# Will this change to a Trainium2 kernel pass its check?

The kernel runs 3 model parts in a row (glmedge, zamba, falcon3) on the 8 cores of one Trainium2 chip. It is written with Tile and Bass and kept as a source tree under src/, which a build step joins into one file. The check builds it, runs it in the instruction-level simulator with the race detector on, and compares the outputs with a reference. The source before the change passes.

## The change

~~~diff
--- a/src/glmedge/plan.py
+++ b/src/glmedge/plan.py
@@ -12,6 +12,7 @@
 V, K_T, Q_T = Place("temp_b", 3840, 256, TILES), Place("temp_b", 4608), Place("temp_b", 5376, 512, 2)
 PROBS, PROBS_T, MIXED = Place("temp_b", 6400, 1536, 2), Place("temp_b", 9472, 1536, 2), Place("temp_b", 12544, 512, TILES)
 SILU, HID, HID_T = Place("temp_a", 0, 768, 2), Place("temp_a", 1536, 768, 2), Place("temp_a", 3072, 1536, 2)
+AT_ONCE = 10
 class Glmedge:
     def __init__(self, k):
         self.k, self.w = k, k.of(NAME)
@@ -54,7 +55,10 @@
         k, w = self.k, self.w
         for tile, piece in self.wo.loads(w["w_o"]):
             k.stream.load(tile, piece)
-        for tile, piece in in_turn(self.gate.loads(w["w_gate"]), self.up.loads(w["w_up"])):
-            k.stream.load(tile, piece, run=2 * HIDDEN)
+        for n, (tile, piece) in enumerate(in_turn(self.gate.loads(w["w_gate"]), self.up.loads(w["w_up"]))):
+            if n < AT_ONCE:
+                k.stream.load(tile, piece, run=2 * HIDDEN)
+            else:
+                k.stream.add("gate and up", tile, piece, run=2 * HIDDEN)
         self.down.add("down", w["w_down"])
 
--- a/src/schedule.py
+++ b/src/schedule.py
@@ -44,6 +44,7 @@
     loom = k.loom
     first, second = Side(mlp.factor(k, g, 0)), Side(mlp.factor(k, g, 1))
     loom.until(lambda: first.done, first, last)
+    k.stream.need("gate and up")
     loom.weave(mlp.gate_up(k, g, 0, (0, 1)), second, last)
     k.read_rank()
     z.load_weights()
@@ -69,6 +70,7 @@
         yield wait
         if i in g.turned:
             break
+    yield 6000 if i else 2000
     yield from inproj.factors(k, z, i)
     yield 1000
     yield from end
@@ -98,13 +100,14 @@
         loom.weave(inproj.project_steps_and_states(k, z, i), *filter(None, [before]), *rest)
         first = Side(chain.decays_and_links(k, z, i))
         k.stream.need("values")
-        loom.weave(inproj.project_values(k, z, i), *filter(None, [before]), first, *rest)
+        loom.weave(inproj.project_values(k, z, i, (0, 1)), *filter(None, [before]), first, *rest)
         if before:
             loom.until(lambda: before.done, before, first, *rest)
             k.stream.need("out")
             loom.weave(out.project_out(k, z, i - 1), first, *rest)
             ends.append(Side(first_output() if i == 1 else zamba_finish.finish(k, z, i - 1, g.x2[i - 1])))
             rest = sides + ends
+        loom.weave(inproj.project_values(k, z, i, (2, 3)), first, *rest)
         before = Side(chain.values_and_mix(k, z, i))
         k.stream.need("gate")
         loom.weave(inproj.project_gate(k, z, i), first, before, *rest)
--- a/src/zamba/finish.py
+++ b/src/zamba/finish.py
@@ -1,12 +1,12 @@
 from src.common.exchange import sums
 from src.common.norms import rstd_of_parts
 from src.common.residual import X3, add_parts
-from src.common.types import ALU, BF16, OWN, P, TILES
+from src.common.types import ALU, BF16, OWN, P
 from src.zamba.config import ALL_CHANNELS, EPS
 def finish(k, z, i, x2):
     nc = k.nc
     yield k.exchange.left(("a", i))
-    total = yield from add_parts(k, k.exchange.a[i][:], on_pe=i == TILES - 1)
+    total = yield from add_parts(k, k.exchange.a[i][:], on_pe=i != 1)
     factor = z.stat(3)
     rstd_of_parts(k, factor[:], sums(k.exchange.a[i][:]), ALL_CHANNELS, EPS)
     x3 = z.x3[i] = k.arena.tile(X3, [P, OWN], BF16, "x3", i)
--- a/src/zamba/inproj.py
+++ b/src/zamba/inproj.py
@@ -33,15 +33,16 @@
         k.stream.mark = nc.tensor.matmul(bank[:, :P], z.wbc[:, n, :], k.exchange.operand(i, n), start=n == 0, stop=n == KT - 1)
         yield P
     to_tokens(k, z, i, z.row[i], slice(TILES_U - 1, TILES_U))
-def project_values(k, z, i):
+def project_values(k, z, i, tiles):
     bank = z.u_bank[i][0]
-    for m in range(TILES_U - 1):
+    for m in tiles:
         for n in range(KT):
             w = z.wval[n, m * P : m * P + P]
             to = bank[:, m * P : m * P + P]
             k.stream.mark = k.nc.tensor.matmul(to, w, k.exchange.operand(i, n), start=n == 0, stop=n == KT - 1)
             yield P
-    to_tokens(k, z, i, z.row[i], slice(0, TILES_U - 1))
+    if m == TILES_U - 2:
+        to_tokens(k, z, i, z.row[i], slice(0, TILES_U - 1))
 def project_gate(k, z, i):
     bank, _ = k.arena.pair("z")
     for n in range(KT):
~~~

## Review

The diff splits project_values into two weaves in src/schedule.py, adds a need for "gate and up", and adds a yield of 6000 or 2000. This read of src/schedule.py is to find out which steps stand between the two halves on the loom, and which sides run beside them.

~~~text
$ cat -n src/schedule.py | sed -n '36,115p'
36	    loom.until(lambda: norm.done and attend[2].done, norm, attend[2])
37	    def last_tile():
38	        yield k.exchange.left(("a", 2))
39	        yield from wo.attention_out(k, g, 2, side=True)
40	        yield from wo.second_norm(k, g, 2)
41	        yield from mlp.factor(k, g, 2)
42	    return Side(last_tile())
43	def mlp_part(k, g, z, f, last):
44	    loom = k.loom
45	    first, second = Side(mlp.factor(k, g, 0)), Side(mlp.factor(k, g, 1))
46	    loom.until(lambda: first.done, first, last)
47	    loom.weave(mlp.gate_up(k, g, 0, (0, 1)), second, last)
48	    k.read_rank()
49	    z.load_weights()
50	    loom.until(lambda: last.done and second.done, second, last)
51	    z.make_constants()
52	    f.make_constants()
53	    sides, keys_0 = [], Side(keys.turn_keys(k, f, 0), 8000)
54	    for i in range(3):
55	        if i < 2:
56	            loom.weave(mlp.gate_up(k, g, i + 1, (0,)), keys_0, *sides)
57	        k.stream.need("down")
58	        loom.weave(mlp.turn_hidden(k, g, i, 0))
59	        loom.weave(mlp.turn_hidden(k, g, i, 1))
60	        loom.weave(mlp.down(k, g, i), *sides)
61	        sides.append(Side(finished(k, g, z, i), 3000 if i < 2 else 0))
62	        if i < 2:
63	            loom.weave(mlp.gate_up(k, g, i + 1, (1,)), keys_0, *sides)
64	    drain(keys_0)
65	    return sides
66	def finished(k, g, z, i):
67	    end = glmedge_finish.finish(k, g, i)
68	    for wait in end:
69	        yield wait
70	        if i in g.turned:
71	            break
72	    yield from inproj.factors(k, z, i)
73	    yield 1000
74	    yield from end
75	def zamba_part(k, g, z, f, sides):
76	    loom = k.loom
77	    z.start()
78	    turned = Side(keys.turn_keys(k, f, 1))
79	    ends, before = [turned], None
80	    def first_output():
81	        end = zamba_finish.finish(k, z, 0, g.x2[0])
82	        for wait in end:
83	            if 0 in z.x3:
84	                break
85	            yield wait
86	        yield 3000
87	        while not turned.done:
88	            yield 500
89	        decode = falcon3_chain.decode(k, f, z.x3[0])
90	        yield next(decode)
91	        yield next(decode)
92	        yield from end
93	        yield from decode
94	    for i in range(3):
95	        loom.until(lambda: i in z.row, *sides, *ends)
96	        rest = sides + ends
97	        k.stream.need("states")
98	        loom.weave(inproj.project_steps_and_states(k, z, i), *filter(None, [before]), *rest)
99	        first = Side(chain.decays_and_links(k, z, i))
100	        k.stream.need("values")
101	        loom.weave(inproj.project_values(k, z, i), *filter(None, [before]), first, *rest)
102	        if before:
103	            loom.until(lambda: before.done, before, first, *rest)
104	            k.stream.need("out")
105	            loom.weave(out.project_out(k, z, i - 1), first, *rest)
106	            ends.append(Side(first_output() if i == 1 else zamba_finish.finish(k, z, i - 1, g.x2[i - 1])))
107	            rest = sides + ends
108	        before = Side(chain.values_and_mix(k, z, i))
109	        k.stream.need("gate")
110	        loom.weave(inproj.project_gate(k, z, i), first, before, *rest)
111	        loom.until(lambda: first.done, first, before, *rest)
112	    loom.until(lambda: before.done, before, *ends)
113	    loom.weave(out.project_out(k, z, 2), *ends)
114	    ends.append(Side(zamba_finish.finish(k, z, 2, g.x2[2])))
115	    loom.until(lambda: all(side.done for side in sides + ends), *sides, *ends)
~~~

The first read showed out.project_out for i - 1 at line 105 and the until at line 103 now standing between the two halves of project_values, with sides first and rest beside them. This read of src/zamba/inproj.py, named in the diff, is to find where u_bank is taken and released and what to_tokens reads and writes.

~~~text
$ cat -n src/zamba/inproj.py | sed -n '1,75p'
1	from src.common.exchange import sums
2	from src.common.norms import rstd_of_parts
3	from src.common.types import ALU, BF16, F32, KT, P, WIDTH
4	from src.zamba.config import CHANNELS, EPS, HEADS, TAPS
5	from src.zamba.plan import DIAGONAL, FACTOR_ROW, SILU_Z, TILES_U
6	def factors(k, z, i):
7	    nc = k.nc
8	    factor = z.factor[i] = z.stat(i)
9	    rstd_of_parts(k, factor[:], sums(k.exchange.b[i][:]), WIDTH, EPS)
10	    diagonal = k.arena.tile(DIAGONAL, [P, 2, P], BF16, "diagonal", i)
11	    nc.vector.tensor_scalar_mul(diagonal[:, 0, :], k.consts.ident[:], factor[:])
12	    nc.vector.scalar_tensor_tensor(diagonal[:, 1, :], k.consts.ident[:], factor[:], diagonal[:, 0, :], ALU.mult, ALU.subtract)
13	    yield 1500
14	    bank = k.arena.single("factor_row")
15	    for part in range(2):
16	        nc.tensor.matmul(bank[:, :P], k.consts.ones[:], diagonal[:, part, :], start=part == 0, stop=part == 1)
17	    z.row[i] = k.arena.tile(FACTOR_ROW, [P, P], F32, "factor_row", i)
18	    nc.scalar.copy(z.row[i][:], bank[:, :P])
19	def to_tokens(k, z, i, row, tiles):
20	    count = tiles.stop - tiles.start
21	    raw = z.u_bank[i][tiles.start // (TILES_U - 1)][:, : count * P].rearrange("p (m f) -> p m f", m=count)
22	    out = z.u[:, tiles, TAPS - 1 + i * P : TAPS - 1 + i * P + P]
23	    k.nc.vector.tensor_tensor(out, raw, row[:].unsqueeze(1).to_broadcast([P, count, P]), ALU.mult)
24	def project_steps_and_states(k, z, i):
25	    nc = k.nc
26	    z.u_bank[i] = k.arena.pair("u")
27	    bank = z.u_bank[i][1]
28	    z.steps[i] = bank[:, P : P + HEADS]
29	    for n in range(KT):
30	        k.stream.mark = nc.tensor.matmul(z.steps[i], k.exchange.operand(i, n), z.wdt[:, n, :], start=n == 0, stop=n == KT - 1)
31	        yield 50
32	    for n in range(KT):
33	        k.stream.mark = nc.tensor.matmul(bank[:, :P], z.wbc[:, n, :], k.exchange.operand(i, n), start=n == 0, stop=n == KT - 1)
34	        yield P
35	    to_tokens(k, z, i, z.row[i], slice(TILES_U - 1, TILES_U))
36	def project_values(k, z, i):
37	    bank = z.u_bank[i][0]
38	    for m in range(TILES_U - 1):
39	        for n in range(KT):
40	            w = z.wval[n, m * P : m * P + P]
41	            to = bank[:, m * P : m * P + P]
42	            k.stream.mark = k.nc.tensor.matmul(to, w, k.exchange.operand(i, n), start=n == 0, stop=n == KT - 1)
43	            yield P
44	    to_tokens(k, z, i, z.row[i], slice(0, TILES_U - 1))
45	def project_gate(k, z, i):
46	    bank, _ = k.arena.pair("z")
47	    for n in range(KT):
48	        to = bank[:, :CHANNELS]
49	        k.stream.mark = k.nc.tensor.matmul(to, k.exchange.operand(i, n), z.wz[n], start=n == 0, stop=n == KT - 1)
50	        yield CHANNELS
51	    z.silu_z[i] = k.arena.tile(SILU_Z, [P, CHANNELS], BF16, "silu_z", i)
52	    k.tables.silu(z.silu_z[i][:], bank[:, :CHANNELS], scale=z.factor[i][:])
~~~

Lines 26, 37 and 44 showed u_bank[i] taken by k.arena.pair at line 26, and its bank 0 filled by project_values and last read by to_tokens at line 44; no release was printed. This read of src/common/arena.py, found by the name k.arena, is to find how pairs and singles rotate and what frees a bank.

~~~text
$ cat -n src/common/arena.py | sed -n '1,75p'
1	from typing import NamedTuple
2	from concourse.bass import MemoryType
3	from src.common.types import BF16, F32, P
4	REGIONS = {
5	    "gate_up": 49152,
6	    "down": 24576,
7	    "qkv": 16384,
8	    "wo": 8192,
9	    "zin": 37120,
10	    "ring_a": 3 * 4128,
11	    "ring_b": 3 * 4128,
12	    "small_x": 1024,
13	    "const": 4288,
14	    "resid": 6784,
15	    "partial": 2 * 4128,
16	    "temp_a": 9216,
17	    "temp_b": 23072,
18	}
19	BANK = 2048
20	class Place(NamedTuple):
21	    region: str
22	    offset: int
23	    size: int = 0
24	    copies: int = 1
25	    def at(self, i):
26	        return START[self.region] + self.offset + (i % self.copies) * self.size
27	def starts():
28	    at, out = 0, {}
29	    for name, size in REGIONS.items():
30	        assert size % 32 == 0, name
31	        out[name] = at
32	        at += size
33	    return out
34	START = starts()
35	class Arena:
36	    MAIN, SIDE, SINGLE = (0, 2), (4,), (6, 7)
37	    def __init__(self, tc, stack):
38	        self.sbuf = stack.enter_context(tc.sbuf_pool(name="arena", bufs=1))
39	        self.psum = stack.enter_context(tc.psum_pool(name="banks", bufs=1))
40	        self.turn = {self.MAIN: 0, self.SIDE: 0, self.SINGLE: 0}
41	    def tile(self, place, shape, dtype, name, i=0):
42	        width = 4 if dtype == F32 else 2
43	        for n in shape[1:]:
44	            width *= n
45	        end = place.offset + (place.size * place.copies if place.size else width)
46	        assert end <= REGIONS[place.region] and (not place.size or width <= place.size), (name, end, width)
47	        return self.sbuf.tile(list(shape), dtype, name=f"{name}_{i}", offset=place.at(i))
48	    def _banks(self, name, slots, size, dtype):
49	        self.turn[slots] += 1
50	        at = slots[(self.turn[slots] - 1) % len(slots)] * BANK
51	        return self.psum.tile([P, size // (4 if dtype == F32 else 2)], dtype, name=name, offset=at)
52	    def pair(self, name):
53	        self.turn[self.MAIN] += 1
54	        at = self.MAIN[(self.turn[self.MAIN] - 1) % len(self.MAIN)]
55	        return [self.psum.tile([P, 512], F32, name=f"{name}_{n}", offset=(at + n) * BANK) for n in range(2)]
56	    def wide(self, name):
57	        return self._banks(name, self.SIDE, 2 * BANK, F32)
58	    def single(self, name, dtype=F32):
59	        return self._banks(name, self.SINGLE, BANK, dtype)
~~~

Lines 36 and 52 to 55 showed that pair alternates between banks 0 and 1 and banks 2 and 3 by a bare turn count, so a second pair taken between the halves lands on u_bank[i]. This read of src/zamba/out.py, called at line 105 of src/schedule.py, asks how many pairs project_out takes.

~~~text
$ cat -n src/zamba/out.py | sed -n '1,45p'
1	from src.common.exchange import sums
2	from src.common.norms import sum_squares
3	from src.common.residual import PARTIAL
4	from src.common.transposes import turn
5	from src.common.types import ALU, BF16, CORES, OWN, P
6	from src.zamba.plan import MIX_T
7	def turn_gated(k, z, i):
8	    nc = k.nc
9	    gated, square = z.gated[i], z.stat(3)
10	    bank = k.arena.single("mix_t", BF16)[:].rearrange("p (n f) -> p n f", n=8)
11	    turn(nc, k.consts, bank, [gated[:, m * P : m * P + P] for m in range(4)])
12	    mix_t = z.mix_t[i] = k.arena.tile(MIX_T, [P, 4, P], BF16, "mix_t", i)
13	    nc.vector.tensor_tensor(mix_t[:], bank[:, :4, :], k.vectors["g_o"].unsqueeze(2).to_broadcast([P, 4, P]), ALU.mult)
14	    partial = z.partial = k.arena.tile(PARTIAL, [P, CORES, OWN + 2], BF16, "zpartial", i)
15	    sum_squares(nc, square[:], gated[:].rearrange("p (s c) -> p s c", s=2), partial[:, :2, :OWN])
16	    nc.vector.tensor_copy(sums(partial[:]), square[:].unsqueeze(1).to_broadcast([P, CORES, 1]))
17	def project_out(k, z, i):
18	    nc, partial, mix_t = k.nc, z.partial, z.mix_t[i]
19	    for half in range(2):
20	        for c, (bank, copy) in enumerate(zip(k.arena.pair("zout"), (nc.scalar.copy, nc.vector.tensor_copy))):
21	            first = half * 1024 + c * 512
22	            for m in range(4):
23	                w = z.wo[m, slice(first, first + 512)]
24	                k.stream.mark = nc.tensor.matmul(bank[:], mix_t[:, m, :], w, start=m == 0, stop=m == 3)
25	                yield 512
26	            copy(partial[:, first // OWN : first // OWN + 2, :OWN], bank[:].rearrange("p (s c) -> p s c", s=2))
27	    k.exchange.scatter(("a", i), k.exchange.a[i][:], partial[:])
~~~

Lines 19 and 20 of src/zamba/out.py gave two pairs per project_out, one per half, so the second likely falls on u_bank[i] unless another taker shifts the turn. This grep over src asks who else takes a pair, and which lines use the u_bank, steps and need names.

~~~text
$ grep -rnE '\.pair\(|u_bank|z\.steps|stream\.(need|add)\(' src
src/schedule.py:57:        k.stream.need("down")
src/schedule.py:97:        k.stream.need("states")
src/schedule.py:100:        k.stream.need("values")
src/schedule.py:104:            k.stream.need("out")
src/schedule.py:109:        k.stream.need("gate")
src/common/stream.py:50:            self.k.stream.add(label, tile, piece)
src/zamba/inproj.py:21:    raw = z.u_bank[i][tiles.start // (TILES_U - 1)][:, : count * P].rearrange("p (m f) -> p m f", m=count)
src/zamba/inproj.py:26:    z.u_bank[i] = k.arena.pair("u")
src/zamba/inproj.py:27:    bank = z.u_bank[i][1]
src/zamba/inproj.py:28:    z.steps[i] = bank[:, P : P + HEADS]
src/zamba/inproj.py:30:        k.stream.mark = nc.tensor.matmul(z.steps[i], k.exchange.operand(i, n), z.wdt[:, n, :], start=n == 0, stop=n == KT - 1)
src/zamba/inproj.py:37:    bank = z.u_bank[i][0]
src/zamba/inproj.py:46:    bank, _ = k.arena.pair("z")
src/zamba/decay.py:7:    nc.vector.scalar_tensor_tensor(x[:], z.steps[i], z.factor[i][:], z.bias, ALU.mult, ALU.add)
src/zamba/plan.py:20:        self.fade, self.decays, self.cross, self.row, self.steps, self.u_bank, self.val_t, self.gated, self.mix_t = {}, {}, {}, {}, {}, {}, {}, {}, {}
src/zamba/plan.py:32:        v.pair("g_a_zamba", w["g_a"])
src/zamba/out.py:20:        for c, (bank, copy) in enumerate(zip(k.arena.pair("zout"), (nc.scalar.copy, nc.vector.tensor_copy))):
src/glmedge/mlp.py:15:    banks = [k.arena.pair("gate_up") for _ in halves]
src/glmedge/mlp.py:40:        for c, (bank, copy) in enumerate(zip(k.arena.pair("down"), (nc.scalar.copy, nc.vector.tensor_copy))):
src/glmedge/plan.py:49:        self.k.vectors.pair("g_m", self.w["g_m"])
src/glmedge/wo.py:5:    bank = k.arena.wide("wo") if side else k.arena.pair("wo")[0]
src/glmedge/qkv.py:5:    bank, _ = k.arena.pair("qkv")
src/falcon3/chain.py:15:    k.stream.need("falcon3 qkv")
src/falcon3/chain.py:26:    k.stream.need("falcon3 values")
src/falcon3/chain.py:29:    k.stream.need("falcon3 out")
src/falcon3/plan.py:23:        v.pair("g_a_falcon", w["g_a"])
src/falcon3/plan.py:54:            k.stream.add("falcon3 values", tile, *((tile[:, b, :], source[:, b, :]) for b in range(4)))
~~~

The list gave arena.pair takers in inproj.py, out.py, mlp.py, wo.py and qkv.py, none in decay or falcon3, so between the halves only zout takes pairs and its half 1 returns to u_bank[i]. This grep over lib/concourse asks where a tile placed by offset over an older one is released.

~~~text
$ grep -rnE 'offset: int|offset=offset|overlap|released|stale|use.after' lib/concourse
(library or docs, not printed)
~~~

The grep pointed to lib/concourse/tile_rust.pyi lines 75, 101 and 128, where release flags and an offset argument are declared, without saying when an older tile is released. This read of that file asks what placing a tile by offset over a live one does to later accesses of the older tile.

~~~text
$ cat -n lib/concourse/tile_rust.pyi | sed -n '66,144p'
(library or docs, not printed)
~~~

Lines 111 to 129 of tile_rust.pyi gave only the signature with offset, not what happens to the older tile. This grep over docs asks for the rule on tiles placed by offset, on older tiles that are overwritten, and on what the build or the simulator reports then.

~~~text
$ grep -rnE 'offset=|placed|overlap|release|older tile|now another|unwritten|[Dd]eadlock|later access' docs
(library or docs, not printed)
~~~

The grep pointed to docs/SKILL.md lines 167 and 169, which name the Tile page programming-models/02-tile.md for pool.tile with an offset and for compile deadlocks, but gave no rule. This grep over that page asks which lines state what happens when an older offset tile is used after a newer one.

~~~text
$ grep -rnE 'offset=N|offset=|same bytes|Deadlock|older tile|old tile' docs/trainium-docs/programming-models/02-tile.md
(library or docs, not printed)
~~~

The page answered at line 48 that a tile's first write waits for the last use of earlier tiles on its bytes, and at line 206, for a manual_schedule region, that the compile stops when a pool slot needed by one instruction is freed only by a later one on the same engine. This grep over src asks whether the kernel keeps the written order on PE, and where stream.load, add and need, touched by the diff, are defined.

~~~text
$ grep -rnE 'manual_schedule|high_priority|TileContext|def (need|add|load|pump|weave|until|add_parts|drain)\b|on_pe' src
src/schedule.py:118:    with k.tc.manual_schedule(engines=ENGINES):
src/common/stream.py:13:    def load(self, tile, *pieces, run=RUN):
src/common/stream.py:20:    def add(self, label, tile, *pieces, run=RUN):
src/common/stream.py:31:    def need(self, label):
src/common/stream.py:48:    def add(self, label, source):
src/common/weave.py:10:    def drain(self):
src/common/weave.py:14:def drain(*sides):
src/common/weave.py:24:    def weave(self, main, *sides):
src/common/weave.py:29:    def until(self, ready, *sides):
src/common/vectors.py:30:    def load(self):
src/common/residual.py:9:def add_parts(k, parts, on_pe):
src/common/residual.py:10:    if on_pe:
src/build.py:158:def load(name):
src/zamba/finish.py:9:    total = yield from add_parts(k, k.exchange.a[i][:], on_pe=i == TILES - 1)
src/glmedge/finish.py:6:    total = yield from add_parts(k, k.exchange.a[i][:], on_pe=i == TILES - 1)
~~~

Line 118 of src/schedule.py opens tc.manual_schedule with engines=ENGINES, which keeps the written order where ENGINES says so; stream.py holds load, add and need. This read of schedule.py asks which parts run inside that block.

~~~text
$ cat -n src/schedule.py | sed -n '116,135p'
116	def run(k):
117	    g, z, f = Glmedge(k), Zamba(k), Falcon3(k)
118	    with k.tc.manual_schedule(engines=ENGINES):
119	        loads(k, g, z, f)
120	        sides = mlp_part(k, g, z, f, attention_part(k, g))
121	        f.load_weights()
122	        falcon3_rope.spread_zero(k, f)
123	        zamba_part(k, g, z, f, sides)
~~~

Lines 118 to 123 of schedule.py put loads, mlp_part and zamba_part inside manual_schedule, while the engines it fixes come from ENGINES, not yet shown. This grep over src asks whether ENGINES contains PE, and what the label of stream.add and need does, for the new "gate and up" entry of the diff.

~~~text
$ grep -rnE 'ENGINES|EngineType|\blabel\b|self\.mark|stream\.mark' src
src/schedule.py:9:ENGINES = {getattr(mybir.EngineType, name) for name in ("PE", "Activation", "DVE", "Pool", "SP")}
src/schedule.py:118:    with k.tc.manual_schedule(engines=ENGINES):
src/common/stream.py:12:        self.mark = None
src/common/stream.py:20:    def add(self, label, tile, *pieces, run=RUN):
src/common/stream.py:21:        self.queue.append((label, tile, pieces, run))
src/common/stream.py:25:        if self.mark:
src/common/stream.py:26:            self.k.tc.add_manual_dep(section, self.mark.ins.name, BEHIND, reason="the stream follows PE")
src/common/stream.py:31:    def need(self, label):
src/common/stream.py:32:        while any(one[0] == label for one in self.queue):
src/common/stream.py:48:    def add(self, label, source):
src/common/stream.py:50:            self.k.stream.add(label, tile, piece)
src/common/root.py:20:        for arm in self.k.tc.SwitchCoreId([mybir.EngineType.Pool], n=NODE):
src/common/root.py:26:        for arm in self.k.tc.SwitchCoreId([mybir.EngineType.SP], n=NODE):
src/zamba/inproj.py:30:        k.stream.mark = nc.tensor.matmul(z.steps[i], k.exchange.operand(i, n), z.wdt[:, n, :], start=n == 0, stop=n == KT - 1)
src/zamba/inproj.py:33:        k.stream.mark = nc.tensor.matmul(bank[:, :P], z.wbc[:, n, :], k.exchange.operand(i, n), start=n == 0, stop=n == KT - 1)
src/zamba/inproj.py:42:            k.stream.mark = k.nc.tensor.matmul(to, w, k.exchange.operand(i, n), start=n == 0, stop=n == KT - 1)
src/zamba/inproj.py:49:        k.stream.mark = k.nc.tensor.matmul(to, k.exchange.operand(i, n), z.wz[n], start=n == 0, stop=n == KT - 1)
src/zamba/out.py:24:                k.stream.mark = nc.tensor.matmul(bank[:], mix_t[:, m, :], w, start=m == 0, stop=m == 3)
src/glmedge/mlp.py:21:                k.stream.mark = nc.tensor.matmul(to[:, :HALF], x, w[n, at], start=n == 0, stop=n == KT - 1)
src/glmedge/mlp.py:44:                k.stream.mark = nc.tensor.matmul(bank[:], g.hid_t[i][:, m, :], w, start=m == 0, stop=m == BLOCKS - 1)
src/glmedge/wo.py:8:        k.stream.mark = nc.tensor.matmul(bank[:, :OWN], mixed, g.wo[n], start=n == 0, stop=n == KT - 1)
src/glmedge/qkv.py:10:            k.stream.mark = nc.tensor.matmul(bank[:, at], x, w[n], start=first, stop=last, skip_group_check=True)
~~~

Line 9 of src/schedule.py answers that PE and DVE are in ENGINES, so line 118 keeps their written order; stream.py lines 21 and 32 show add queueing under a label and need looping until none is left. This verdict asks whether the wait of zout half 1 on u_bank stops the build.

## Verdict

1. The change puts out.project_out(k, z, i - 1) between values (0, 1) and (2, 3). It also queues part of gate and up, adds a yield and sets on_pe for tile 0 of zamba.
2. Before, inproj.py line 44 was the last use of u_bank[i][0], written before project_out took a bank.
3. arena.py lines 36 and 52 to 55 alternate pairs between banks 0, 1 and 2, 3. The list of .pair( calls in src shows no other taker between the halves: decay, falcon3 and both finishes have none. At i = 1, u takes one pair; out.py lines 19 and 20 take the other for half 0 and u's pair for half 1.
4. The Tile page says a first write to an offset tile waits for the last use of older tiles on its bytes. The last use of u_bank[1][0] is now to_tokens after values (2, 3), and those matmuls are written after zout half 1.
5. schedule.py lines 9 and 118 fix the written order on PE and DVE. The first matmul of half 1 waits for later PE matmuls and for to_tokens behind them: a cycle, which weighs most. For a manual_schedule region, the page names a close case as a stop of the compile: an instruction needs a pool slot, and nothing frees it but an instruction written later for that same engine.
6. Still open: how Stream.add issues loads for "gate and up", the PE path of add_parts on exchange.a[0], and the yield's effect on side order. Each was not read through and weighs less than the cycle.

Forecast: deadlock.

## The check

~~~text
tile_stack_glmedge_zamba_falcon3.py: 47 modules, 1499 lines
E   concourse.bass_interp.DeadlockException: Deadlock detected!
E   Tile zout_0_2327 (needed by I-2329, InstMatmult from src/zamba/out.py:24) is waiting for a slot of tag 'offset=4096 bytes=2048 bufs=1 align_bytes=32' of pool 'banks' (bufs=1); all of that tag's slots are held by u_0_2128.
E   If the tiles on a line above must be live at the same time, raise bufs= for their tag or give some of them another tag.
E   If tiles on the same bytes must be live at the same time, give one of them other bytes, for example with offset= or a larger ring window.
Core 0 deadlocked waiting for tile slot zout_0_2327 (space=PSUM, bytes=262144, tag=Some("offset=4096 bytes=2048 bufs=1 align_bytes=32_banks_98")) in I-2329
(cores stuck: [0]; every core's waits and its program are in check.log)
1 failed
~~~

## Finding the cause

The run answered that the build stops: zout_0 at offset 4096, written at src/zamba/out.py line 24, waits for a slot that u_0 holds. Since decays_and_links runs beside the halves, this read of src/zamba/chain.py, named by chain in src/schedule.py, asks which u rows its sides use.

~~~text
$ cat -n src/zamba/chain.py | sed -n '1,75p'
1	from src.zamba.conv import convolve_states, convolve_values
2	from src.zamba.decay import fades, step_sizes
3	from src.zamba.link import links
4	from src.zamba.mix import mix, values_by_token
5	from src.zamba.out import turn_gated
6	def decays_and_links(k, z, i):
7	    steps = step_sizes(k, z, i)
8	    yield 4500
9	    fades(k, z, i, steps)
10	    yield 1000
11	    convolve_states(k, z, i)
12	    yield 2500
13	    links(k, z, i)
14	def values_and_mix(k, z, i):
15	    yield 1200
16	    convolve_values(k, z, i)
17	    yield 1500
18	    with_dt = values_by_token(k, z, i)
19	    yield 1200
20	    while i not in z.silu_z:
21	        yield 300
22	    mix(k, z, i, with_dt)
23	    yield 2000
24	    turn_gated(k, z, i)
~~~

Lines 6 to 24 showed decays_and_links calling convolve_states and links, and convolve_values only in values_and_mix, which for the same i starts after both halves; banks were not shown. This read of src/common/residual.py, found by add_parts in the earlier grep, asks which bank and waits the on_pe branch takes, since the diff turns it on for tile 0.

~~~text
$ cat -n src/common/residual.py | sed -n '1,40p'
1	from src.common.arena import Place
2	from src.common.exchange import sums
3	from src.common.norms import sum_squares
4	from src.common.transposes import turn
5	from src.common.types import ALU, AXIS, BF16, CORES, F32, OWN, P, TILES
6	X1, X2, X3 = Place("resid", 0, 1024, TILES), Place("resid", 3072, 512, TILES), Place("resid", 0, 1024, TILES)
7	SENT, JUNK = Place("resid", 4608, 544, TILES), Place("resid", 6240)
8	PARTIAL, TOTAL = Place("partial", 0, 4128, 2), Place("temp_a", 8192)
9	def add_parts(k, parts, on_pe):
10	    if on_pe:
11	        bank = k.arena.single("parts")
12	        for r in range(CORES):
13	            k.nc.tensor.matmul(bank[:, :OWN], k.consts.ident[:], parts[:, r, :OWN], start=r == 0, stop=r == CORES - 1)
14	        return bank[:, :OWN]
15	    total = k.arena.tile(TOTAL, [P, OWN], F32, "total")
16	    for at in (slice(n, n + OWN // 4) for n in range(0, OWN, OWN // 4)):
17	        k.nc.vector.tensor_reduce(total[:, at].unsqueeze(2), parts[:, :, at].rearrange("p r c -> p c r"), AXIS.X, ALU.add)
18	        yield 700
19	    return total[:]
20	def send_turned(k, i, x, gain):
21	    nc = k.nc
22	    sent = k.arena.tile(SENT, [P, OWN + 2], BF16, "sent", i)
23	    junk = k.arena.tile(JUNK, [P, OWN], BF16, "junk")
24	    sum_squares(nc, sums(sent[:]), x, junk[:])
25	    bank = k.arena.single("turned", BF16)[:].rearrange("p (n f) -> p n f", n=8)
26	    turn(nc, k.consts, bank, [x[:, j::2] for j in range(2)])
27	    out = sent[:, :OWN].rearrange("p (n f) -> p n f", n=2)
28	    nc.vector.tensor_tensor(out, bank[:, :2, :], gain.unsqueeze(2).to_broadcast([P, 2, P]), ALU.mult)
29	    k.exchange.gather(("b", i), k.exchange.b[i][:], sent[:])
~~~

Line 21 of src/common/stream.py appends to a queue and line 32 loops on a label. This read of stream.py asks in which order need issues the queue and what the added entry waits for.

~~~text
$ cat -n src/common/stream.py | sed -n '1,52p'
1	from collections import deque
2	from concourse import mybir
3	from src.common.arena import Place
4	from src.common.types import BF16, P
5	DEPTH, RUN = 16, 2048
6	RATE = 220.0
7	BEHIND = mybir.DependencyInfo(mybir.DependencyClass.Sync, mybir.DependencyReason.DATA)
8	class Stream:
9	    def __init__(self, k):
10	        self.k, self.turn, self.queue = k, 0, deque()
11	        self.ring = [k.tc.alloc_semaphore(f"stream_{n}") for n in range(DEPTH)]
12	        self.mark = None
13	    def load(self, tile, *pieces, run=RUN):
14	        sem = self.ring[self.turn % DEPTH]
15	        self.turn += 1
16	        with self.k.tc.tile_critical(name=f"load_{self.turn}", done={(sem, 16 * len(pieces)): [tile]}) as section:
17	            for dst, src in pieces:
18	                self.k.nc.sync.dma_start(dst, src, max_dma_last_dim=run).then_inc(sem, 16)
19	        return section
20	    def add(self, label, tile, *pieces, run=RUN):
21	        self.queue.append((label, tile, pieces, run))
22	    def _next(self):
23	        _, tile, pieces, run = self.queue.popleft()
24	        section = self.load(tile, *pieces, run=run)
25	        if self.mark:
26	            self.k.tc.add_manual_dep(section, self.mark.ins.name, BEHIND, reason="the stream follows PE")
27	        return sum(dst.nbytes() for dst, _ in pieces)
28	    def flow(self):
29	        while True:
30	            yield self._next() / RATE if self.queue else 500
31	    def need(self, label):
32	        while any(one[0] == label for one in self.queue):
33	            self._next()
34	class Weight:
35	    VIEWS = {"tile": "(n p) c -> p n c", "run": "(p n) c -> p n c", "pair": "(r p j) c -> p r j c"}
36	    def __init__(self, k, place, name, rows, columns, each, order="tile"):
37	        self.k, self.each, self.order, self.tiles = k, each, order, []
38	        for first in range(0, rows // P, each):
39	            at = Place(place.region, place.offset + first * columns * 2)
40	            self.tiles.append(k.arena.tile(at, [P, each, columns], BF16, f"{name}_{first}"))
41	    def loads(self, source):
42	        pairs = self.order == "pair"
43	        view = source.rearrange(self.VIEWS[self.order], p=P, **({"j": 2} if pairs else {}))
44	        step = self.each // 2 if pairs else self.each
45	        for i, tile in enumerate(self.tiles):
46	            to = tile[:].rearrange("p (r j) c -> p r j c", j=2) if pairs else tile[:]
47	            yield tile, (to, view[:, i * step : i * step + step])
48	    def add(self, label, source):
49	        for tile, piece in self.loads(source):
50	            self.k.stream.add(label, tile, piece)
51	    def __getitem__(self, at):
52	        n, columns = at if isinstance(at, tuple) else (at, slice(None))
~~~

Residual lines 10 to 14 take a single bank with no yield, and stream lines 21 to 23 and 31 to 33 issue the queue first in, first out. This read of src/zamba/finish.py, a hunk of the diff, asks whether a yield stands between taking the parts bank and its last use, which could hold a rotating single bank.

~~~text
$ cat -n src/zamba/finish.py | sed -n '1,30p'
1	from src.common.exchange import sums
2	from src.common.norms import rstd_of_parts
3	from src.common.residual import X3, add_parts
4	from src.common.types import ALU, BF16, OWN, P
5	from src.zamba.config import ALL_CHANNELS, EPS
6	def finish(k, z, i, x2):
7	    nc = k.nc
8	    yield k.exchange.left(("a", i))
9	    total = yield from add_parts(k, k.exchange.a[i][:], on_pe=i != 1)
10	    factor = z.stat(3)
11	    rstd_of_parts(k, factor[:], sums(k.exchange.a[i][:]), ALL_CHANNELS, EPS)
12	    x3 = z.x3[i] = k.arena.tile(X3, [P, OWN], BF16, "x3", i)
13	    nc.vector.scalar_tensor_tensor(x3[:], total, factor[:], x2[:], ALU.mult, ALU.add)
14	    arrived = k.exchange.b[i]
15	    k.root.send(arrived[:], lambda r: arrived[:, r, :OWN], x3[:])
16	    yield 12000
17	    k.root.store((k.outs[1][i * P : i * P + P, :].rearrange("p (r c) -> p r c", c=OWN), arrived[:, :, :OWN]))
~~~

This read of src/zamba/link.py, named by chain.py line 3, asks which banks links takes and whether it reads any value rows of z.u, because it can be written before the second half of the values.

~~~text
$ cat -n src/zamba/link.py | sed -n '1,40p'
1	from src.common.types import ALU, BF16, P
2	from src.zamba.config import HEADS
3	from src.zamba.plan import CROSS
4	def links(k, z, i):
5	    nc = k.nc
6	    bank = k.arena.single("cross")[:].rearrange("p (j f) -> p j f", j=4)
7	    for j in range(i + 1):
8	        nc.tensor.matmul(bank[:, j, :], z.put[j][:], z.get[i][:], start=True, stop=True)
9	    cross = z.cross[i] = k.arena.tile(CROSS, [P, 3, P], BF16, "cross", i)
10	    nc.vector.tensor_tensor(cross[:, i, :], bank[:, i, :], k.consts.upto[:], ALU.mult)
11	    if i:
12	        nc.vector.tensor_copy(cross[:, :i, :], bank[:, :i, :])
13	    nc.vector.tensor_tensor(z.fade[i][:], z.fade[i][:], cross[:, i, :].unsqueeze(1).to_broadcast([P, HEADS, P]), ALU.mult)
~~~

This read of src/zamba/conv.py, named by chain.py line 1, asks which tiles of z.u convolve_states reads, since to_tokens for the values is now written later.

~~~text
$ cat -n src/zamba/conv.py | sed -n '1,40p'
1	from src.common.types import BF16, P
2	from src.zamba.config import STATE, TAPS
3	from src.zamba.plan import GET, PUT, TILES_U, VAL_T
4	def taps(k, z, i, tiles):
5	    bank = k.arena.single("conv")
6	    for at, m in enumerate(tiles):
7	        for j in range(TAPS):
8	            u = z.u[:, m, i * P + j : i * P + j + P]
9	            k.nc.tensor.matmul(bank[:, at * P : at * P + P], z.taps_d[:, m * TAPS + j, :], u, start=j == 0, stop=j == TAPS - 1)
10	    return bank
11	def convolve_states(k, z, i):
12	    bank = taps(k, z, i, [TILES_U - 1])
13	    z.put[i], z.get[i] = k.arena.tile(PUT, [STATE, P], BF16, "put", i), k.arena.tile(GET, [STATE, P], BF16, "get", i)
14	    k.tables.silu(z.put[i][:], bank[:STATE, :P])
15	    k.tables.silu(z.get[i][:], bank[STATE:, :P])
16	def convolve_values(k, z, i):
17	    bank = taps(k, z, i, range(TILES_U - 1))
18	    z.val_t[i] = k.arena.tile(VAL_T, [P, TILES_U - 1, P], BF16, "val_t", i)
19	    k.tables.silu(z.val_t[i][:].rearrange("p m f -> p (m f)"), bank[:])
~~~

Finish lines 9 to 13 have no yield in the on_pe branch between taking and last using the parts bank, link.py reads no z.u, and conv.py line 12 reads just the last tile of z.u for the states. This patch asks whether one pair per project_out lets the build order the split values.

The message names zout_0 at offset 4096, needed by the matmul at src/zamba/out.py line 24 and held by u_0. Arena.pair in src/common/arena.py alternates two pairs. At i = 1, project_steps_and_states takes one pair as u, and out.py line 20 takes a pair in each half: the other one, then u's. The change wrote the weave of project_values (2, 3) after project_out, so u_0 still has matmuls and to_tokens ahead of it in the written order. Half 1 waits for them, to_tokens on DVE reads what those matmuls write, the matmuls stand behind half 1 on PE, and manual_schedule fixes that order. The inserted weave of tiles (2, 3) set it off. One pair taken before the loop over halves serves both and leaves u alone.

~~~diff
--- a/src/zamba/out.py
+++ b/src/zamba/out.py
@@ -16,8 +16,9 @@
     nc.vector.tensor_copy(sums(partial[:]), square[:].unsqueeze(1).to_broadcast([P, CORES, 1]))
 def project_out(k, z, i):
     nc, partial, mix_t = k.nc, z.partial, z.mix_t[i]
+    banks = k.arena.pair("zout")
     for half in range(2):
-        for c, (bank, copy) in enumerate(zip(k.arena.pair("zout"), (nc.scalar.copy, nc.vector.tensor_copy))):
+        for c, (bank, copy) in enumerate(zip(banks, (nc.scalar.copy, nc.vector.tensor_copy))):
             first = half * 1024 + c * 512
             for m in range(4):
                 w = z.wo[m, slice(first, first + 512)]
~~~

The build likely orders the kernel, because u keeps its banks until to_tokens and zout reuses its own pair after each copy. The run likely passes with outputs matching the reference; the open risk is the queued "gate and up" loads, not settled by the first failure.

~~~text
tile_stack_glmedge_zamba_falcon3.py: 47 modules, 1500 lines
Relative error of output 0 in the simulator: 4.297e-03
Relative error of output 1 in the simulator: 6.472e-03
Relative error of output 2 in the simulator: 7.220e-03
1 passed
~~~

The fix was run again with one part left out at a time (lines of the changed kernel):
- src/zamba/out.py:19: needed; without it: E   NameError: name 'banks' is not defined
- src/zamba/out.py:20: needed; without it: E   concourse.bass_interp.DeadlockException: Deadlock detected!

## Why

The change wrote project_values for tiles (2, 3) after out.project_out in src/schedule.py. At i = 1, project_steps_and_states takes a pair as u, and project_out took a pair per half in src/zamba/out.py; Arena.pair alternates between two, so half 1's zout_0 fell on u_0's bank. Its first matmul waited for the slot u_0 held; u_0's last use, to_tokens on DVE, needs values matmuls written later on PE, listed in manual_schedule's ENGINES. The build stopped, naming zout_0 and u_0. Taking one pair for both halves passed; with line 19 kept, a pair per half in line 20 deadlocked again. In these runs, the kernel failed where zout took the bank of u between the two halves of the values, and held where the next tile on that bank was written after the values' to_tokens.

Read before the verdict: src/schedule.py:36-115, src/zamba/inproj.py:1-75, src/common/arena.py:1-75, src/zamba/out.py:1-45, lib/concourse/tile_rust.pyi:66-144, src/schedule.py:116-135.
